# Will this change to a Trainium2 kernel pass its check?

The kernel runs 3 model parts in a row (cnx2, whispe, mpt1b) on the 8 cores of one Trainium2 chip. It is written with Tile and Bass and kept as a source tree under src/, which a build step joins into one file. The check builds it, runs it in the instruction-level simulator with the race detector on, and compares the outputs with a reference. The source before the change passes.

## The change

~~~diff
--- a/src/common/norm.py
+++ b/src/common/norm.py
@@ -11,7 +11,7 @@
     m = L.pool.mark(nc.gpsimd.tensor_tensor(rs[:], rs[:], power, ALU.pow))
     s.last(L.pool, rs, g.t["power"])
     return m
-def pair_norm(g, s, key, src, z, src_tensor, eps, after=(), keep=None):
+def pair_norm(g, s, key, src, z, src_tensor, eps, after=(), keep=None, meanwhile=None):
     t, L, nc = g.t, g.lanes, g.nc
     act, dve = L.act, L.dve
     st, mv, rs = (t[n + key] for n in ("st", "mv", "rs"))
@@ -26,7 +26,10 @@
         m_k = (act.mark(nc.scalar.copy(keep[:], src)),)
         s.done(m_k[0], keep, src_tensor)
     dve.wait(dve.mark(nc.vector.bn_aggr(mv[:], st[:])))
-    dve.wait(inverse_deviation(g, s, rs, mv[:, 1:2], eps, t["power"][:, 0:1]), *m_k)
+    m_r = inverse_deviation(g, s, rs, mv[:, 1:2], eps, t["power"][:, 0:1])
+    if meanwhile:
+        meanwhile()
+    dve.wait(m_r, *m_k)
     m = dve.mark(nc.vector.tensor_scalar(z[:], src if keep is None else keep[:], mv[:, 0:1], rs[:, 0:1], ALU.subtract, ALU.mult))
     s.done(m, st, mv, rs, z, src_tensor, *([keep] if m_k else []))
     return m, m_k
--- a/src/mpt1b/fold.py
+++ b/src/mpt1b/fold.py
@@ -1,8 +1,8 @@
 from src.common.consts import ALU
-def fold(g, s, n, alone):
+def fold(g, s, n, alone=False, tiles=range(8)):
     t, L, nc = g.t, g.lanes, g.nc
     w, cols = t[f"w{n}3"], t["cols3"]
-    for k in range(8):
+    for k in tiles:
         if alone:
             first = L.dve.mark(nc.vector.tensor_scalar_mul(w[:, k, :], w[:, k, :], cols[:, k:k + 1]))
         else:
--- a/src/mpt1b/plan.py
+++ b/src/mpt1b/plan.py
@@ -13,7 +13,7 @@
     "S3": ("s1", 4352, [128, 128], F32), "T3": ("s1", 4864, [128, 129], F32), "P3": ("s1", 5408, [128, 128], BF),
     "D3": ("s1", 5920, [128, 128], BF), "mix3": ("s1", 6176, [128, 128], BF), "pT3": ("s1", 11584, [128, 2, 64, 2], BF),
     "o3": ("s1", 6432, [128, 128], BF), "y1r": ("s1", 6944, [128, 1024], BF), "y2": ("s1", 8992, [128, 1024], BF),
-    "rows3": ("const", 7424, [16, 128], BF), "mx3": ("s1", 11520, [128, 1], F32), "sm3": ("s1", 11552, [128, 1], F32),
+    "rows3": ("const", 7424, [16, 128], BF), "mxT": ("s1", 11520, [128, 1], F32), "smT": ("s1", 11552, [128, 1], F32),
 }
 ARRIVALS = ("rmix3", "ry2")
 
--- a/src/mpt1b/scores.py
+++ b/src/mpt1b/scores.py
@@ -4,7 +4,7 @@
 def scores(g, s, b_s, b_t):
     t, L, nc = g.t, g.lanes, g.nc
     pe, act, dve, pool = L.all
-    S, T, P, D, mx, sm = (t[n] for n in ("S3", "T3", "P3", "D3", "mx3", "sm3"))
+    S, T, P, D, mx, sm = (t[n] for n in ("S3", "T3", "P3", "D3", "mxT", "smT"))
     caches = [t[f"KT{c}"] for c in range(8)]
     for h in range(2):
         for b in range(64):
--- a/src/schedule.py
+++ b/src/schedule.py
@@ -49,19 +49,19 @@
         fold(g, s)
         columns(g, s, t["rows2"], config2.N_COLS, b[0], t["cols2"])
     st.issue("load.residual", load1.residual(g), queue=g.nc.scalar)
-    st.issue("load.K0", g.K[:4], after=[t["h12"]])
+    st.issue("load.K0", g.K[:4] + load2.qkv_weights(g), after=[t["h12"]])
     consts.selections(g.nc, t, L)
     qkv3.slope_bias(g)
     with L.section("cnx2.up") as s:
         mix3.clear_weights(g, s)
         grn.sizes(g, s, up(g, s))
     grn.send(g)
+    st.issue("load.wq", g.w3[:1] + g.K[4:6])
     with L.section("cnx2.gap2") as s:
         flip(g, s, 0)
         flip(g, s, 1)
         columns(g, s, t["rows3"], 16, b[1], t["cols3"])
-        warm(g, s, 4, b[7], t["wup1a"])
-    st.issue("load.qkv", load2.qkv_weights(g) + g.K[4:6], after=[t["allp1"]])
+        warm(g, s, 4, b[7], t["wdn1"])
     for c in range(3):
         with L.section(f"cnx2.down{c}") as s:
             ready = None
@@ -70,7 +70,7 @@
                 act_table(g, ACT.Exp)
             down1.down(g, s, c, ready)
         down1.send(g, c)
-    st.issue("load.K6", g.K[6:] + g.wo2[:1], sent=[t["yp12"]])
+    st.issue("load.K6", g.K[6:7], sent=[t["yp12"]])
     with L.section("cnx2.owned") as s:
         down1.down(g, s, 3, only=0)
         m = merge(g, s, False, b[6])
@@ -89,8 +89,9 @@
         down1.down(g, s, 3, only=1, ring="down1 rest")
         for c in range(2, 7):
             flip(g, s, c)
+        fold3(g, s, "q")
     down1.send(g, 3)
-    st.issue("load.o2", g.wo2[1:], sent=[t["hs2b"]])
+    st.issue("load.o2", g.wo2, sent=[t["hs2b"]])
     a = g.attention = Attention(g)
     with L.section("whispe.first") as s:
         m_q, m_k, m_v = qkv(g, s)
@@ -99,56 +100,80 @@
         a.soft(s, 0)
         a.scores(s, 1)
         a.scores(s, 2, m_v)
-        a.weigh(s, 0)
+        a.norm(s, 0)
+        a.turn(s, 0)
         a.largest(s, 1)
         a.value(s, 0, m_v)
         a.keep(s, 0)
     a.send_first()
     g.root.collect("y0", t["y0"], 4)
-    st.issue("load.w3", g.mlp2 + g.w3, after=[t["rmixA"]])
+    st.issue("load.w3", g.mlp2 + g.w3[1:2] + g.K[7:] + g.w3[2:], after=[t["rmixA"]])
 def first_rows(g):
     t, b, st, L, a = g.t, g.banks, g.stream, g.lanes, g.attention
     with L.section("whispe.attend") as s:
         a.soft(s, 1)
         a.largest(s, 2)
         a.scores(s, 3)
-        for q in range(1, 7):
+        for q in (1, 2):
+            a.norm(s, q)
+            a.turn(s, q)
             a.soft(s, q + 1)
-            a.weigh(s, q)
-            if q < 6:
-                a.largest(s, q + 2)
-            if q > 1:
-                a.value(s, q - 1)
-            if q < 5:
-                a.scores(s, q + 3)
-            if q > 2:
-                a.keep(s, q - 2)
-            if q == 4:
-                m_o = oproj(g, s, True, b[0])
-        m_z, m_k = pair_norm(g, s, "_A", b[0][:], t["zA"], b[0], config2.EPS, [m_o], keep=t["x2A"])
+            a.largest(s, q + 2)
+            if q == 1:
+                a.scores(s, 4)
+        a.value(s, 1)
+        m_o = oproj(g, s, True, b[0])
+        a.soft(s, 4)
+        a.norm(s, 3)
+        a.norm(s, 4)
+        a.turn(s, 3)
+        a.scores(s, 5)
+        m_z, m_k = pair_norm(g, s, "_A", b[0][:], t["zA"], b[0], config2.EPS, [m_o], keep=t["x2A"], meanwhile=lambda: a.largest(s, 5))
+        a.turn(s, 4)
+        a.value(s, 2)
+        a.soft(s, 5)
+        a.scores(s, 6)
+        a.keep(s, 1)
+        a.largest(s, 6)
+        to_channels(g, s, t["zA"], pair_blocks, (b[0], b[2]), [((t["hAa"], t["hAb"]), t["cols2"], config2.COL_GM, config2.COL_BM)], ([m_z, *m_k], [m_z, a.marks["exp", 5]]))
+        a.scores(s, 7)
+        a.soft(s, 6)
+        a.largest(s, 7)
+        a.soft(s, 7)
         act_table(g, ACT.Gelu_apprx_tanh)
-        a.weigh(s, 7)
+        a.norm(s, 5)
+        a.norm(s, 6)
+        a.value(s, 3)
+        a.keep(s, 2)
+        a.norm(s, 7)
+        m = mlp_first.up(g, s, b[0])
+        a.turn(s, 5)
+        a.value(s, 4)
+        a.turn(s, 6)
+        a.keep(s, 3)
+        a.keep(s, 4)
+        mlp_first.down(g, s, b[2:4], m, a.marks["exp", 7], a.marks["exp", 6])
+    mlp_first.send(g)
+    with L.section("whispe.attend2") as s:
+        a.value(s, 5)
+        a.turn(s, 7)
         a.value(s, 6)
         a.keep(s, 5)
-        to_channels(g, s, t["zA"], pair_blocks, (b[0], b[2]), [((t["hAa"], t["hAb"]), t["cols2"], config2.COL_GM, config2.COL_BM)], ([m_z, *m_k], [m_z, a.marks["exp", 5]]))
         a.value(s, 7)
         a.keep(s, 6)
         a.keep(s, 7)
     a.send()
-    with L.section("whispe.mlpA") as s:
-        fold3(g, s, "q", True)
-        mlp_first.up_down(g, s, b[0], b[2:4])
-    mlp_first.send(g)
     st.issue("load.V0", g.V[:2], after=[t["rypAb"]])
 def own_rows(g):
     t, b, st, L = g.t, g.banks, g.stream, g.lanes
     with L.section("whispe.owned") as s:
-        fold3(g, s, "k", False)
-        oproj(g, s, False, b[4])
+        fold3(g, s, "k", tiles=range(4))
         mlp_first.owned(g, s, b[0])
     mlp_first.send_owned(g)
     with L.section("whispe.normB") as s:
-        m, _ = pair_norm(g, s, "_B", b[4][:], t["zB"], b[4], config2.EPS, keep=t["x2B"])
+        fold3(g, s, "k", tiles=range(4, 8))
+        m = oproj(g, s, False, b[4])
+        m, _ = pair_norm(g, s, "_B", b[4][:], t["zB"], b[4], config2.EPS, [m], keep=t["x2B"])
         merge(g, s, True, b[7])
         to_mlp = t["zB"], pair_blocks, (b[5], b[6]), [((t["hsBa"], t["hsBb"]), t["cols2"], config2.COL_GM, config2.COL_BM)], ([m], [m])
         to_channels(g, s, *to_mlp, chunks=(0,))
@@ -169,7 +194,7 @@
         qkv3.queries(g, s, b[0], m)
     g.root.collect("y0B", t["y0B"], 4)
     with L.section("mpt1b.scores") as s:
-        m_w = fold3(g, s, "v", False)
+        m_w = fold3(g, s, "v")
         m = scores(g, s, b[1], b[2])
         m = *m, qkv3.values(g, s, b[3], m_w)
         act_table(g, ACT.Gelu_apprx_tanh)
--- a/src/whispe/attend.py
+++ b/src/whispe/attend.py
@@ -1,13 +1,13 @@
 from src.common import softmax
 from src.common.consts import ALU, BF
 from src.common.order import Ring
-from src.whispe.config import COL_V
+from src.whispe.config import AHEAD, COL_V
 class Attention:
     def __init__(self, g):
         b, t = g.banks, g.t
         self.g, self.marks = g, {}
         self.score = Ring(b[3], b[4], b[2])
-        self.weight = Ring(*((t[f"P{i}"], t[f"mx{i}"], t[f"sm{i}"]) for i in range(2)))
+        self.weight = Ring(*((t[f"Pw{i}"], t[f"mx{i}"], t[f"sm{i}"]) for i in range(AHEAD)))
         self.turned = Ring((b[5], t["PT0"]), (b[6], t["PT1"]))
         self.out = Ring(b[7], b[1])
         self.slot = {}
@@ -31,16 +31,19 @@
         self.score.give(at, m)
         s.done(m, P, mx, sm, bank)
     def credit_of(self, q):
-        return [self.marks[k, q - 2] for k in ("norm", "T") if (k, q - 2) in self.marks]
-    def weigh(self, s, q):
+        return [self.marks[k, q - AHEAD] for k in ("norm", "T") if (k, q - AHEAD) in self.marks]
+    def norm(self, s, q):
+        dve = self.g.lanes.dve
+        at, (P, mx, sm) = self.slot["P", q]
+        softmax.inverse(self.g, sm, self.marks["exp", q])
+        m = self.marks["norm", q] = dve.mark(self.g.nc.vector.tensor_scalar_mul(P[:], P[:], sm[:, 0:1]))
+        s.done(m, P, sm)
+    def turn(self, s, q):
         t, L, nc = self.g.t, self.g.lanes, self.g.nc
         pe, act, dve, pool = L.all
         at, (P, mx, sm) = self.slot["P", q]
-        softmax.inverse(self.g, sm, self.marks["exp", q])
-        m = self.marks["norm", q] = dve.mark(nc.vector.tensor_scalar_mul(P[:], P[:], sm[:, 0:1]))
-        s.done(m, P, sm)
         turn, (bank, PT) = self.slot["PT", q] = self.turned.take(pe)
-        pe.wait(m)
+        pe.wait(self.marks["norm", q])
         ps = bank[:].bitcast(BF)
         for k in range(4):
             m = nc.tensor.transpose(ps[:, k * 128:(k + 1) * 128], P[:, k * 128:(k + 1) * 128], t["ident"][:])
--- a/src/whispe/config.py
+++ b/src/whispe/config.py
@@ -1,5 +1,6 @@
 EPS = 1e-5
 SCALE = 0.125
+AHEAD = 4
 CHUNKS = ((0, 1), (2,), (3,))
 COL_GA, COL_BA, COL_GM, COL_BM, COL_Q, COL_K, COL_V, COL_UP = 0, 8, 16, 24, 32, 33, 34, 35
 COL_UP1, COL_GRN1 = 39, 43
--- a/src/whispe/mlp_first.py
+++ b/src/whispe/mlp_first.py
@@ -1,17 +1,22 @@
 from src.common.consts import ACT, ALU
 from src.whispe.config import ROW_UP, tile_of
-def up_down(g, s, b_up, downs):
+def up(g, s, bank):
     t, L, nc = g.t, g.lanes, g.nc
-    pe, act, dve, pool = L.all
     for m in range(4):
-        out, cols = b_up[:, 64 * m:64 * m + 64], slice(128 * m, 128 * m + 128)
+        out, cols = bank[:, 64 * m:64 * m + 64], slice(128 * m, 128 * m + 128)
         nc.tensor.matmul(out, t["brows"][:, cols], t["pick"][:, ROW_UP, :], start=True, stop=False)
         for kk in range(8):
             mm = nc.tensor.matmul(out, t["wup2"][:, tile_of(kk), cols], t["hA" + "ab"[kk // 4]][:, kk % 4, :], start=False, stop=(kk == 7))
-    act.wait(pe.mark(mm))
-    m = act.mark(nc.scalar.activation(t["hidA"][:].rearrange("p m q -> p (m q)"), b_up[:, :256], ACT.Gelu_apprx_tanh))
-    s.done(m, t["hidA"], b_up)
-    pe.wait(m)
+    mm = L.pe.mark(mm)
+    s.done(mm, *(t[n] for n in ("brows", "pick", "wup2", "hAa", "hAb")), bank)
+    L.act.wait(mm)
+    m = L.act.mark(nc.scalar.activation(t["hidA"][:].rearrange("p m q -> p (m q)"), bank[:, :256], ACT.Gelu_apprx_tanh))
+    s.done(m, t["hidA"], bank)
+    return m
+def down(g, s, downs, *after):
+    t, L, nc = g.t, g.lanes, g.nc
+    pe, act, dve, pool = L.all
+    pe.wait(*after)
     for c, (lane, copy) in enumerate(((dve, nc.vector.tensor_copy), (act, nc.scalar.copy))):
         for m in range(4):
             for h in range(2):
@@ -19,7 +24,7 @@
                 mm = nc.tensor.matmul(downs[c][64 * h:64 * h + 64, :256], t["hidA"][:, m, :], t["wdn2"][:, m, at:at + 256], start=(m == 0), stop=(m == 3))
         lane.wait(pe.mark(mm))
         s.done(lane.mark(copy(t["ypA" + "ab"[c]][:], downs[c][:, :256])), t["ypA" + "ab"[c]], downs[c])
-    s.last(pe, *(t[n] for n in ("brows", "pick", "wup2", "hAa", "hAb", "hidA", "wdn2")), b_up, *downs)
+    s.last(pe, t["hidA"], t["wdn2"], *downs)
 def send(g):
     t = g.t
     for c in "ab":
--- a/src/whispe/plan.py
+++ b/src/whispe/plan.py
@@ -14,7 +14,7 @@
     "z2": ("s2", 2048, [128, 512], BF), "zA": ("s2", 3072, [128, 512], BF), "zB": ("s2", 2048, [128, 512], BF),
     "hs2a": ("s2", 4096, [128, 4, 64], BF), "hs2b": ("s2", 4608, [128, 4, 64], BF),
     "qT": ("s2", 5120, [128, 512], BF), "kT": ("s2", 6144, [128, 512], BF), "v2": ("s2", 7168, [128, 4, 128], BF),
-    "P0": ("s2", 8192, [128, 512], BF), "P1": ("s2", 9216, [128, 512], BF),
+    **{f"Pw{i}": ("s2", at, [128, 512], BF) for i, at in enumerate((8192, 9216, 19072, 20096))},
     "PT0": ("s2", 10240, [128, 4, 128], BF), "PT1": ("s2", 11264, [128, 4, 128], BF),
     "mixA": ("s2", 12288, [128, 64], BF), "mixT": ("s2", 12416, [128, 8, 4, 16], BF), "x2A": ("s2", 13440, [128, 512], F32),
     "hAa": ("s2", 15488, [128, 4, 64], BF), "hAb": ("s2", 16000, [128, 4, 64], BF), "hidA": ("s2", 16512, [128, 4, 64], BF),
@@ -22,7 +22,7 @@
     "x2B": ("s2", 19072, [128, 512], F32), "hsBa": ("s2", 21120, [128, 4, 64], BF), "hsBb": ("s2", 21632, [128, 4, 64], BF),
     "y10": ("s2", 22144, [128, 512], BF), "y11": ("s2", 2048, [128, 512], BF),
     **{n: (*where, F32) for n, where in stats_plan(("_2", "_A", "_3", "_B"), "s2", 23168).items()},
-    **{n: ("s2", 23680 + 32 * i, [128, 1], F32) for i, n in enumerate(("mx0", "mx1", "sm0", "sm1"))},
+    **{f"{n}{2 * r + i}": (region, at + 64 * j + 32 * i, [128, 1], F32) for r, (region, at) in enumerate((("s2", 23680), ("s1", 12160))) for j, n in enumerate(("mx", "sm")) for i in range(2)},
 }
 ARRIVALS = ("h2a", "h2b", "hma", "hmb", "yA", "rmixA", "rmix", "rypAa", "rypAb", "rsA", "yr20", "yr21", "yr22")
 
~~~

## Review

The change moves whispe attention work and loads, adds two slots to the weight ring, and renames some tiles. Which order of sections, loads, waits and sends does src/schedule.py set before the change, in lines 1 to 80?

~~~text
$ cat -n src/schedule.py | sed -n '1,80p'
1	from src.cnx2 import down as down1, grn, load as load1, norm as norm1
2	from src.cnx2.conv import conv
3	from src.cnx2.fold import fold
4	from src.cnx2.merge import merge
5	from src.cnx2.up import up
6	from src.common import consts
7	from src.common.consts import ACT
8	from src.common.norm import pair_norm
9	from src.common.order import Ring
10	from src.common.transpose import columns, pair_blocks, to_channels
11	from src.common.warm import act_table, warm
12	from src.mpt1b import config as config3, load as load3, mix as mix3, out as out3, qkv as qkv3
13	from src.mpt1b.cache import flip
14	from src.mpt1b.fold import fold as fold3
15	from src.mpt1b.scores import scores
16	from src.whispe import config as config2, load as load2, mlp, mlp_first
17	from src.whispe.attend import Attention
18	from src.whispe.oproj import oproj
19	from src.whispe.qkv import qkv
20	def run(g):
21	    b = g.banks
22	    g.rings = {"flip": Ring(*b[3:7]), "late": Ring(b[3], b[7]), "down1": Ring(*b[0:6]), "down1 rest": Ring(b[1], b[2]), "down2": Ring(*(b[i] for i in (2, 4, 5, 7, 0, 3, 6)))}
23	    begin(g)
24	    layer_1(g)
25	    enter_whispe(g)
26	    first_rows(g)
27	    own_rows(g)
28	    next_token(g)
29	    end(g)
30	def begin(g):
31	    nc, t, st = g.nc, g.t, g.stream
32	    st.issue("load.window", load1.window(g))
33	    st.issue("load.vectors1", load1.vectors(g), queue=nc.scalar)
34	    consts.identities(nc, t, g.lanes)
35	    with g.lanes.section("begin.warm") as s:
36	        warm(g, s, 3, g.banks[5], t["brows"], by="ones")
37	    st.issue("load.up1", load1.up_weights(g))
38	    g.K, g.V = load3.cache(g, "K"), load3.cache(g, "V")
39	    g.wo2, g.mlp2, g.w3 = load2.out_weights(g), load2.mlp(g), load3.weights(g)
40	    st.issue("load.down1", load1.down_weights(g) + load2.vectors(g) + load2.bias_rows(g) + load3.vectors(g))
41	def layer_1(g):
42	    t, b, st, L = g.t, g.banks, g.stream, g.lanes
43	    with L.section("cnx2.rows") as s:
44	        act_table(g, ACT.Gelu_apprx_tanh)
45	        norm1.channels(g, s, norm1.norm(g, s, conv(g, s)))
46	    norm1.send(g)
47	    with L.section("cnx2.gap") as s:
48	        warm(g, s, 14, b[7], t["wup1a"])
49	        fold(g, s)
50	        columns(g, s, t["rows2"], config2.N_COLS, b[0], t["cols2"])
51	    st.issue("load.residual", load1.residual(g), queue=g.nc.scalar)
52	    st.issue("load.K0", g.K[:4], after=[t["h12"]])
53	    consts.selections(g.nc, t, L)
54	    qkv3.slope_bias(g)
55	    with L.section("cnx2.up") as s:
56	        mix3.clear_weights(g, s)
57	        grn.sizes(g, s, up(g, s))
58	    grn.send(g)
59	    with L.section("cnx2.gap2") as s:
60	        flip(g, s, 0)
61	        flip(g, s, 1)
62	        columns(g, s, t["rows3"], 16, b[1], t["cols3"])
63	        warm(g, s, 4, b[7], t["wup1a"])
64	    st.issue("load.qkv", load2.qkv_weights(g) + g.K[4:6], after=[t["allp1"]])
65	    for c in range(3):
66	        with L.section(f"cnx2.down{c}") as s:
67	            ready = None
68	            if c == 0:
69	                ready = grn.scale(g, s)
70	                act_table(g, ACT.Exp)
71	            down1.down(g, s, c, ready)
72	        down1.send(g, c)
73	    st.issue("load.K6", g.K[6:] + g.wo2[:1], sent=[t["yp12"]])
74	    with L.section("cnx2.owned") as s:
75	        down1.down(g, s, 3, only=0)
76	        m = merge(g, s, False, b[6])
77	        m, _ = pair_norm(g, s, "_2", b[6][:], t["z2"], b[6], config2.EPS, [m], keep=t["y0"])
78	        to_whispe = t["z2"], pair_blocks, (b[7], b[0]), [((t["hs2a"], t["hs2b"]), t["cols2"], config2.COL_GA, config2.COL_BA)], ([m], [m])
79	        to_channels(g, s, *to_whispe, chunks=(0,))
80	    with L.section("cnx2.owned2") as s:
~~~

src/schedule.py continues past line 80. Which order of attention, first MLP, owned rows and mpt1b sections follows in lines 81 to 160, before the change?

~~~text
$ cat -n src/schedule.py | sed -n '81,160p'
81	        to_channels(g, s, *to_whispe, chunks=(1,))
82	def enter_whispe(g):
83	    t, b, st, L = g.t, g.banks, g.stream, g.lanes
84	    for c in "ab":
85	        g.ex.gather(t["h2" + c][:], t["hs2" + c][:], "R p k c -> S p R k c", alone=(c == "b"))
86	    for h in range(2):
87	        g.ex.gather(t["yA"][:, h, :], t["y0"][64 * h:64 * h + 16, :], "R i c -> S (R i) c")
88	    with L.section("whispe.gap") as s:
89	        down1.down(g, s, 3, only=1, ring="down1 rest")
90	        for c in range(2, 7):
91	            flip(g, s, c)
92	    down1.send(g, 3)
93	    st.issue("load.o2", g.wo2[1:], sent=[t["hs2b"]])
94	    a = g.attention = Attention(g)
95	    with L.section("whispe.first") as s:
96	        m_q, m_k, m_v = qkv(g, s)
97	        a.scores(s, 0, m_q, m_k)
98	        a.largest(s, 0)
99	        a.soft(s, 0)
100	        a.scores(s, 1)
101	        a.scores(s, 2, m_v)
102	        a.weigh(s, 0)
103	        a.largest(s, 1)
104	        a.value(s, 0, m_v)
105	        a.keep(s, 0)
106	    a.send_first()
107	    g.root.collect("y0", t["y0"], 4)
108	    st.issue("load.w3", g.mlp2 + g.w3, after=[t["rmixA"]])
109	def first_rows(g):
110	    t, b, st, L, a = g.t, g.banks, g.stream, g.lanes, g.attention
111	    with L.section("whispe.attend") as s:
112	        a.soft(s, 1)
113	        a.largest(s, 2)
114	        a.scores(s, 3)
115	        for q in range(1, 7):
116	            a.soft(s, q + 1)
117	            a.weigh(s, q)
118	            if q < 6:
119	                a.largest(s, q + 2)
120	            if q > 1:
121	                a.value(s, q - 1)
122	            if q < 5:
123	                a.scores(s, q + 3)
124	            if q > 2:
125	                a.keep(s, q - 2)
126	            if q == 4:
127	                m_o = oproj(g, s, True, b[0])
128	        m_z, m_k = pair_norm(g, s, "_A", b[0][:], t["zA"], b[0], config2.EPS, [m_o], keep=t["x2A"])
129	        act_table(g, ACT.Gelu_apprx_tanh)
130	        a.weigh(s, 7)
131	        a.value(s, 6)
132	        a.keep(s, 5)
133	        to_channels(g, s, t["zA"], pair_blocks, (b[0], b[2]), [((t["hAa"], t["hAb"]), t["cols2"], config2.COL_GM, config2.COL_BM)], ([m_z, *m_k], [m_z, a.marks["exp", 5]]))
134	        a.value(s, 7)
135	        a.keep(s, 6)
136	        a.keep(s, 7)
137	    a.send()
138	    with L.section("whispe.mlpA") as s:
139	        fold3(g, s, "q", True)
140	        mlp_first.up_down(g, s, b[0], b[2:4])
141	    mlp_first.send(g)
142	    st.issue("load.V0", g.V[:2], after=[t["rypAb"]])
143	def own_rows(g):
144	    t, b, st, L = g.t, g.banks, g.stream, g.lanes
145	    with L.section("whispe.owned") as s:
146	        fold3(g, s, "k", False)
147	        oproj(g, s, False, b[4])
148	        mlp_first.owned(g, s, b[0])
149	    mlp_first.send_owned(g)
150	    with L.section("whispe.normB") as s:
151	        m, _ = pair_norm(g, s, "_B", b[4][:], t["zB"], b[4], config2.EPS, keep=t["x2B"])
152	        merge(g, s, True, b[7])
153	        to_mlp = t["zB"], pair_blocks, (b[5], b[6]), [((t["hsBa"], t["hsBb"]), t["cols2"], config2.COL_GM, config2.COL_BM)], ([m], [m])
154	        to_channels(g, s, *to_mlp, chunks=(0,))
155	    with L.section("whispe.normB2") as s:
156	        to_channels(g, s, *to_mlp, chunks=(1,))
157	    for c in "ab":
158	        g.ex.gather(t["hm" + c][:], t["hsB" + c][:], "R p k c -> S p R k c")
159	    with L.section("mpt1b.gap") as s:
160	        act_table(g, ACT.Exp)
~~~

The schedule imports Ring from src/common/order.py, a name that suggests lanes, rings and waits. How do mark, wait, last, done, take and give order engines there?

~~~text
$ cat -n src/common/order.py | sed -n '1,59p'
1	from contextlib import contextmanager
2	class Lane:
3	    def __init__(self, tc, engine, name):
4	        self.engine, self.sem, self.n, self.base = engine, tc.alloc_semaphore(name), 0, 0
5	    def mark(self, inst):
6	        inst.then_inc(self.sem, 1)
7	        self.n += 1
8	        return self, self.n
9	    def wait(self, *marks):
10	        need = {}
11	        for lane, n in marks:
12	            need[lane] = max(n, need.get(lane, 0))
13	        for lane, n in need.items():
14	            if n > lane.base:
15	                self.engine.wait_ge(lane.sem, n - lane.base)
16	class Ring:
17	    def __init__(self, *slots):
18	        self.slots, self.credits, self.n = slots, [()] * len(slots), 0
19	    def take(self, lane):
20	        at = self.n % len(self.slots)
21	        self.n += 1
22	        lane.wait(*self.credits[at])
23	        return at, self.slots[at]
24	    def give(self, at, *marks):
25	        self.credits[at] = marks
26	class Section:
27	    def __init__(self, settled):
28	        self.table, self.tail, self.settled, self.read = {}, [], settled, {}
29	    def done(self, mark, *tensors):
30	        lane, n = mark
31	        self.read.update({id(t): t for t in tensors if id(t) in self.settled})
32	        tensors = [t for t in tensors if id(t) not in self.settled]
33	        if tensors:
34	            self.table.setdefault((lane.sem, n - lane.base), []).extend(t[:] for t in tensors)
35	    def last(self, lane, *tensors):
36	        self.tail.append((lane, tensors))
37	class Lanes:
38	    def __init__(self, tc):
39	        nc = tc.nc
40	        self.tc = tc
41	        self.pe, self.act, self.dve, self.pool = (
42	            Lane(tc, e, n) for e, n in ((nc.tensor, "pe"), (nc.scalar, "act"), (nc.vector, "dve"), (nc.gpsimd, "pool")))
43	        self.all = (self.pe, self.act, self.dve, self.pool)
44	        self.settled = set()
45	    def settle(self, *tensors):
46	        self.settled |= {id(t) for t in tensors}
47	    @contextmanager
48	    def section(self, name):
49	        s = Section(self.settled)
50	        with self.tc.tile_critical(name=name, done=s.table):
51	            yield s
52	            for lane, tensors in s.tail:
53	                s.done((lane, lane.n), *tensors)
54	            used = [lane for lane in self.all if lane.n > lane.base]
55	            for lane in used:
56	                s.table.setdefault((lane.sem, lane.n - lane.base), [])
57	            s.table.setdefault((used[0].sem, 1), []).extend(t[:] for t in s.read.values())
58	        for lane in self.all:
59	            lane.base = lane.n
~~~

Section.done maps semaphore counts to tensors. Which waits do scores, largest, soft, weigh, value and keep make in the old src/whispe/attend.py?

~~~text
$ cat -n src/whispe/attend.py | sed -n '1,80p'
1	from src.common import softmax
2	from src.common.consts import ALU, BF
3	from src.common.order import Ring
4	from src.whispe.config import COL_V
5	class Attention:
6	    def __init__(self, g):
7	        b, t = g.banks, g.t
8	        self.g, self.marks = g, {}
9	        self.score = Ring(b[3], b[4], b[2])
10	        self.weight = Ring(*((t[f"P{i}"], t[f"mx{i}"], t[f"sm{i}"]) for i in range(2)))
11	        self.turned = Ring((b[5], t["PT0"]), (b[6], t["PT1"]))
12	        self.out = Ring(b[7], b[1])
13	        self.slot = {}
14	    def scores(self, s, q, *after):
15	        t, L, nc = self.g.t, self.g.lanes, self.g.nc
16	        at, bank = self.slot["S", q] = self.score.take(L.pe)
17	        L.pe.wait(*after)
18	        for h in range(2):
19	            hp = slice(64 * h, 64 * h + 64)
20	            m = nc.tensor.matmul(bank[hp, :], t["qT"][hp, 64 * q:64 * q + 64], t["kT"][hp, :], start=True, stop=True)
21	        m = self.marks["S", q] = L.pe.mark(m)
22	        s.done(m, t["qT"], t["kT"], bank)
23	    def largest(self, s, q):
24	        at, (P, mx, sm) = self.slot["P", q] = self.weight.take(self.g.lanes.dve)
25	        bank = self.slot["S", q][1]
26	        m = self.marks["max", q] = softmax.largest(self.g, mx, bank[:], self.marks["S", q])
27	        s.done(m, mx, bank)
28	    def soft(self, s, q):
29	        (at, bank), (_, (P, mx, sm)) = self.slot["S", q], self.slot["P", q]
30	        m = self.marks["exp", q] = softmax.exponentials(self.g, P, bank[:], mx, sm, self.marks["max", q], *self.credit_of(q))
31	        self.score.give(at, m)
32	        s.done(m, P, mx, sm, bank)
33	    def credit_of(self, q):
34	        return [self.marks[k, q - 2] for k in ("norm", "T") if (k, q - 2) in self.marks]
35	    def weigh(self, s, q):
36	        t, L, nc = self.g.t, self.g.lanes, self.g.nc
37	        pe, act, dve, pool = L.all
38	        at, (P, mx, sm) = self.slot["P", q]
39	        softmax.inverse(self.g, sm, self.marks["exp", q])
40	        m = self.marks["norm", q] = dve.mark(nc.vector.tensor_scalar_mul(P[:], P[:], sm[:, 0:1]))
41	        s.done(m, P, sm)
42	        turn, (bank, PT) = self.slot["PT", q] = self.turned.take(pe)
43	        pe.wait(m)
44	        ps = bank[:].bitcast(BF)
45	        for k in range(4):
46	            m = nc.tensor.transpose(ps[:, k * 128:(k + 1) * 128], P[:, k * 128:(k + 1) * 128], t["ident"][:])
47	        m = self.marks["T", q] = pe.mark(m)
48	        self.weight.give(at, self.marks["exp", q])
49	        s.done(m, P, t["ident"], bank)
50	        act.wait(m, *([self.marks["PV", q - 2]] if ("PV", q - 2) in self.marks else []))
51	        m = self.marks["PT", q] = act.mark(nc.scalar.copy(PT[:].rearrange("p k q -> p (k q)"), ps[:, :512]))
52	        self.turned.give(turn, m)
53	        s.done(m, PT, bank)
54	    def value(self, s, q, *after):
55	        t, L, nc = self.g.t, self.g.lanes, self.g.nc
56	        PT = self.slot["PT", q][1][1]
57	        at, out = self.slot["O", q] = self.out.take(L.pe)
58	        L.pe.wait(self.marks["PT", q], *after)
59	        for h in range(2):
60	            hp = slice(64 * h, 64 * h + 64)
61	            for k in range(4):
62	                m = nc.tensor.matmul(out[hp, :64], t["v2"][:, k, hp], PT[:, k, hp], start=(k == 0), stop=(k == 3))
63	        m = self.marks["PV", q] = L.pe.mark(m)
64	        s.done(m, PT, t["v2"], out)
65	    def keep(self, s, q):
66	        t, L, nc = self.g.t, self.g.lanes, self.g.nc
67	        (at, out), bias = self.slot["O", q], t["cols2"][:, COL_V:COL_V + 1]
68	        L.dve.wait(self.marks["PV", q])
69	        if q == 0:
70	            s.done(L.dve.mark(nc.vector.tensor_scalar(t["mixA"][:], out[:, :64], bias, None, ALU.add)), t["mixA"])
71	        dst = t["mixT"][:, 4 * (q % 2):4 * (q % 2) + 4, q // 2, :]
72	        m = L.dve.mark(nc.vector.tensor_scalar(dst, out[:, :64].rearrange("p (r i) -> p r i", i=16), bias, None, ALU.add))
73	        self.out.give(at, m)
74	        s.done(m, t["mixT"], out, t["cols2"])
75	    def send_first(self):
76	        t = self.g.t
77	        self.g.ex.gather(t["rmixA"][:], t["mixA"][:], "R p q -> S p R q", alone=True)
78	    def send(self):
79	        t = self.g.t
80	        self.g.ex.scatter(t["rmix"][:], t["mixT"][:].rearrange("p s t i -> p (s t i)"), "R p (S c) -> S p R c")
~~~

Which tiles of src/whispe/plan.py lie at s2 19072 to 21120 beside the new Pw2 and Pw3, and which bytes do the others hold?

~~~text
$ cat -n src/whispe/plan.py | sed -n '1,27p'
1	from src.common.consts import BF, F32
2	from src.common.norm import stats_plan
3	from src.whispe.config import CHUNKS
4	PLAN = {
5	    "wqkv2": ("wb", 0, [128, 3, 8, 128], BF), "wo2a": ("wb", 6144, [128, 4, 1024], BF), "wo2b": ("wb", 14336, [128, 4, 1024], BF),
6	    "wup2": ("wb", 22528, [128, 8, 512], BF), "wdn2": ("wb", 30720, [128, 4, 1024], BF),
7	    **{f"{n}2{c}": ("wb", at + 2048 * tiles[0], [128, len(tiles), 1024], BF) for n, at in (("yp", 6144), ("yr", 14336)) for c, tiles in enumerate(CHUNKS)},
8	    "h2a": ("h1", 0, [128, 8, 4, 64], BF), "h2b": ("h1", 4096, [128, 8, 4, 64], BF),
9	    "hma": ("h1", 0, [128, 8, 4, 64], BF), "hmb": ("h1", 4096, [128, 8, 4, 64], BF),
10	    "yA": ("h1", 8192, [128, 2, 512], BF), "rmixA": ("h1", 10240, [128, 8, 64], BF), "rmix": ("h1", 11264, [128, 8, 64], BF),
11	    "rypAa": ("hd", 4096, [128, 256], BF), "rypAb": ("hd", 4608, [128, 256], BF), "rsA": ("hd", 5120, [128, 512], BF),
12	    "hid2": ("d", 8192, [128, 4, 512], BF),
13	    "rows2": ("s1", 12288, [48, 128], BF),
14	    "z2": ("s2", 2048, [128, 512], BF), "zA": ("s2", 3072, [128, 512], BF), "zB": ("s2", 2048, [128, 512], BF),
15	    "hs2a": ("s2", 4096, [128, 4, 64], BF), "hs2b": ("s2", 4608, [128, 4, 64], BF),
16	    "qT": ("s2", 5120, [128, 512], BF), "kT": ("s2", 6144, [128, 512], BF), "v2": ("s2", 7168, [128, 4, 128], BF),
17	    "P0": ("s2", 8192, [128, 512], BF), "P1": ("s2", 9216, [128, 512], BF),
18	    "PT0": ("s2", 10240, [128, 4, 128], BF), "PT1": ("s2", 11264, [128, 4, 128], BF),
19	    "mixA": ("s2", 12288, [128, 64], BF), "mixT": ("s2", 12416, [128, 8, 4, 16], BF), "x2A": ("s2", 13440, [128, 512], F32),
20	    "hAa": ("s2", 15488, [128, 4, 64], BF), "hAb": ("s2", 16000, [128, 4, 64], BF), "hidA": ("s2", 16512, [128, 4, 64], BF),
21	    "ypAa": ("s2", 17024, [128, 256], BF), "ypAb": ("s2", 17536, [128, 256], BF), "sA": ("s2", 17024, [16, 512], BF), "y1A": ("s2", 18048, [128, 512], BF),
22	    "x2B": ("s2", 19072, [128, 512], F32), "hsBa": ("s2", 21120, [128, 4, 64], BF), "hsBb": ("s2", 21632, [128, 4, 64], BF),
23	    "y10": ("s2", 22144, [128, 512], BF), "y11": ("s2", 2048, [128, 512], BF),
24	    **{n: (*where, F32) for n, where in stats_plan(("_2", "_A", "_3", "_B"), "s2", 23168).items()},
25	    **{n: ("s2", 23680 + 32 * i, [128, 1], F32) for i, n in enumerate(("mx0", "mx1", "sm0", "sm1"))},
26	}
27	ARRIVALS = ("h2a", "h2b", "hma", "hmb", "yA", "rmixA", "rmix", "rypAa", "rypAb", "rsA", "yr20", "yr21", "yr22")
~~~

The change splits up_down of src/whispe/mlp_first.py into up and down. Which tiles and lines does the old function wait for, mark and declare, and what do owned and send do after it?

~~~text
$ cat -n src/whispe/mlp_first.py | sed -n '1,43p'
1	from src.common.consts import ACT, ALU
2	from src.whispe.config import ROW_UP, tile_of
3	def up_down(g, s, b_up, downs):
4	    t, L, nc = g.t, g.lanes, g.nc
5	    pe, act, dve, pool = L.all
6	    for m in range(4):
7	        out, cols = b_up[:, 64 * m:64 * m + 64], slice(128 * m, 128 * m + 128)
8	        nc.tensor.matmul(out, t["brows"][:, cols], t["pick"][:, ROW_UP, :], start=True, stop=False)
9	        for kk in range(8):
10	            mm = nc.tensor.matmul(out, t["wup2"][:, tile_of(kk), cols], t["hA" + "ab"[kk // 4]][:, kk % 4, :], start=False, stop=(kk == 7))
11	    act.wait(pe.mark(mm))
12	    m = act.mark(nc.scalar.activation(t["hidA"][:].rearrange("p m q -> p (m q)"), b_up[:, :256], ACT.Gelu_apprx_tanh))
13	    s.done(m, t["hidA"], b_up)
14	    pe.wait(m)
15	    for c, (lane, copy) in enumerate(((dve, nc.vector.tensor_copy), (act, nc.scalar.copy))):
16	        for m in range(4):
17	            for h in range(2):
18	                at = 512 * h + 256 * c
19	                mm = nc.tensor.matmul(downs[c][64 * h:64 * h + 64, :256], t["hidA"][:, m, :], t["wdn2"][:, m, at:at + 256], start=(m == 0), stop=(m == 3))
20	        lane.wait(pe.mark(mm))
21	        s.done(lane.mark(copy(t["ypA" + "ab"[c]][:], downs[c][:, :256])), t["ypA" + "ab"[c]], downs[c])
22	    s.last(pe, *(t[n] for n in ("brows", "pick", "wup2", "hAa", "hAb", "hidA", "wdn2")), b_up, *downs)
23	def send(g):
24	    t = g.t
25	    for c in "ab":
26	        g.ex.scatter(t["rypA" + c][:], t["ypA" + c][:], "R (h S i) c -> S (R h i) c", sizes={"h": 2, "i": 8})
27	def owned(g, s, bank):
28	    t, L, nc = g.t, g.lanes, g.nc
29	    for h in range(2):
30	        nc.tensor.matmul(bank[:16, :], t["halves"][:, h, :], t["brows"][:, 512 * h:512 * h + 512], start=(h == 0), stop=False)
31	    for c in range(2):
32	        m = nc.tensor.matmul(bank[:16, 256 * c:256 * c + 256], t["sel"][:, 0, :16], t["rypA" + "ab"[c]][:], start=False, stop=(c == 1))
33	    m = L.pe.mark(m)
34	    s.done(m, t["halves"], t["brows"], t["sel"], t["rypAa"], t["rypAb"], bank)
35	    L.dve.wait(m)
36	    s.done(L.dve.mark(nc.vector.tensor_copy(t["sA"][:], bank[:16, :])), t["sA"], bank)
37	def send_owned(g):
38	    g.ex.gather(g.t["rsA"][:], g.t["sA"][:], "R (h i) c -> S (h R i) c", sizes={"h": 2})
39	def total(g, s):
40	    t, L, nc = g.t, g.lanes, g.nc
41	    m = L.dve.mark(nc.vector.tensor_tensor(t["y1A"][:], t["rsA"][:], t["x2A"][:], ALU.add))
42	    s.done(m, t["y1A"], t["rsA"], t["x2A"])
43	    return m
~~~

The change moves to_channels of zA ahead of the last scores. Which waits and banks does to_channels in src/common/transpose.py take, and which marks does it declare for them?

~~~text
$ cat -n src/common/transpose.py | sed -n '1,39p'
1	from src.common.consts import ACT, ALU, BF
2	def row_blocks(c, rows):
3	    return rows, [(128 * (4 * c + i), [(rows * i, i, 4 * c + i)]) for i in range(4)]
4	def pair_blocks(c):
5	    return 64, [(128 * (2 * c + j), [(128 * j + 64 * h, 2 * j + h, 4 * h + 2 * c + j) for h in range(2)]) for j in range(2)]
6	def to_channels(g, s, z, blocks, banks, sets, after, chunks=(0, 1), holds=None):
7	    t, L, nc = g.t, g.lanes, g.nc
8	    for c in chunks:
9	        lane = (L.dve, L.act)[c]
10	        width, parts = blocks(c)
11	        n, ps, m = z.shape[0], banks[c][:].bitcast(BF), None
12	        L.pe.wait(*after[c])
13	        for at, pieces in parts:
14	            first = pieces[0][0]
15	            m = nc.tensor.transpose(ps[:, first:first + n], z[:, at:at + 128], t["ident"][:n, :n])
16	        lane.wait(L.pe.mark(m))
17	        for outs, cols, gain, bias in sets:
18	            for _, pieces in parts:
19	                for off, place, k in pieces:
20	                    out, src, gk = outs[c][:, place], ps[:, off:off + width], cols[:, gain + k:gain + k + 1]
21	                    if len(out.shape) == 3:
22	                        src = src.rearrange("p (c i) -> p c i", i=out.shape[-1])
23	                    bk = None if bias is None else cols[:, bias + k:bias + k + 1]
24	                    if c == 0:
25	                        m = nc.vector.tensor_scalar_mul(out, src, gk) if bk is None else nc.vector.tensor_scalar(out, src, gk, bk, ALU.mult, ALU.add)
26	                    else:
27	                        m = nc.scalar.mul(out, src, gk) if bk is None else nc.scalar.activation(out, src, ACT.Identity, bias=bk, scale=gk)
28	            s.done(lane.mark(m), *(holds or [outs[c]]), banks[c], cols)
29	    s.last(L.pe, z, t["ident"], *(banks[c] for c in chunks))
30	def columns(g, s, rows, n, bank, cols):
31	    t, L, nc = g.t, g.lanes, g.nc
32	    ps = bank[:].bitcast(BF)
33	    m = L.pe.mark(nc.tensor.transpose(ps[:, :n], rows[:n, :], t["ident"][:n, :n]))
34	    s.done(m, rows, t["ident"], bank)
35	    L.dve.wait(m)
36	    m = L.dve.mark(nc.vector.tensor_copy(cols[:, :n], ps[:, :n]))
37	    s.done(m, bank, cols)
38	    L.settle(cols)
39	    return m
~~~

Hazards now: hAa, hAb and bank b0 after to_channels, as up waits for nothing there; Pw2/Pw3 on x2B bytes; new mx and sm in s1; weight ring credits. In the attend.py lines, PE waits for norm in weigh, for ring credits of exp, PT and keep, for PT in value, and for marks passed in. Which docs pages describe tile_critical, its done table, and what is tracked inside the block?

~~~text
$ grep -rnE 'tile_critical|critical section|done table' docs
(library or docs, not printed)
~~~

The weight ring hands over P, mx and sm on exp credits; soft also waits for norm and T through credit_of. Which engine does each step of src/common/softmax.py use, and does inverse wait for the exponentials on the engine that runs it?

~~~text
$ cat -n src/common/softmax.py | sed -n '1,11p'
1	from src.common.consts import ACT, AX
2	def largest(g, mx, src, *after):
3	    g.lanes.dve.wait(*after)
4	    return g.lanes.dve.mark(g.nc.vector.reduce_max(mx[:], src, axis=AX.X, negate=True))
5	def exponentials(g, out, src, mx, total, *after):
6	    g.lanes.act.wait(*after)
7	    return g.lanes.act.mark(g.nc.scalar.activation(out[:], src, ACT.Exp, bias=mx[:, 0:1], accum_out=total[:]))
8	def inverse(g, total, *after):
9	    dve = g.lanes.dve
10	    dve.wait(*after)
11	    dve.wait(dve.mark(g.nc.vector.reciprocal(total[:], total[:])))
~~~

The softmax lines put largest and inverse on DVE and exponentials on ACT. Line 118 of the Tile page says that Tile puts no waits among a section body's own instructions. turn(4) also precedes value(2), so PT0 loses its PV wait. What does that page say of done= and of the waits in a section body?

~~~text
$ cat -n docs/trainium-docs/programming-models/02-tile.md | sed -n '114,175p'
(library or docs, not printed)
~~~

The diff puts mx2, mx3, sm2 and sm3 into region s1 at 12160 to 12256. Which lines of src/ place tiles in s1 or wb, or still name the renamed P0, P1, mx3 or sm3 tiles?

~~~text
$ grep -rnE '"s1"|"wb"|place_all|"P[0-9]"|f"P\{|"mx|"sm[0-9]|up_down|weigh\(|PLAN' src
src/mpt1b/mix.py:14:            m = nc.tensor.transpose(ps[hp, 64 * q:64 * q + 64], t["P3"][hp, 64 * q:64 * q + 64], t["ident"][hp, hp])
src/mpt1b/mix.py:16:    s.done(m, t["P3"], t["ident"], b_p)
src/mpt1b/plan.py:3:PLAN = {
src/mpt1b/plan.py:10:    "z3": ("s1", 0, [128, 512], BF),
src/mpt1b/plan.py:11:    "h3a": ("s1", 1024, [128, 4, 64], BF), "h3b": ("s1", 1536, [128, 4, 64], BF),
src/mpt1b/plan.py:12:    "qT3": ("s1", 3072, [128, 128], BF), "prod3": ("s1", 3328, [128, 128], F32), "vT3": ("s1", 3840, [128, 128], F32),
src/mpt1b/plan.py:13:    "S3": ("s1", 4352, [128, 128], F32), "T3": ("s1", 4864, [128, 129], F32), "P3": ("s1", 5408, [128, 128], BF),
src/mpt1b/plan.py:14:    "D3": ("s1", 5920, [128, 128], BF), "mix3": ("s1", 6176, [128, 128], BF), "pT3": ("s1", 11584, [128, 2, 64, 2], BF),
src/mpt1b/plan.py:15:    "o3": ("s1", 6432, [128, 128], BF), "y1r": ("s1", 6944, [128, 1024], BF), "y2": ("s1", 8992, [128, 1024], BF),
src/mpt1b/plan.py:16:    "rows3": ("const", 7424, [16, 128], BF), "mx3": ("s1", 11520, [128, 1], F32), "sm3": ("s1", 11552, [128, 1], F32),
src/mpt1b/scores.py:7:    S, T, P, D, mx, sm = (t[n] for n in ("S3", "T3", "P3", "D3", "mx3", "sm3"))
src/main.py:27:        for plan in (consts.PLAN, plan1.PLAN, plan2.PLAN, plan3.PLAN, root.PLAN):
src/main.py:28:            t.update(arena.place_all(plan))
src/cnx2/plan.py:3:PLAN = {
src/cnx2/plan.py:9:    "xT0": ("s1", 0, [128, 4, 102], BF), "xT1": ("s1", 832, [128, 4, 102], BF), "z1": ("s1", 1664, [96, 1024], BF),
src/cnx2/plan.py:10:    "hs1": ("s1", 3712, [128, OWN // ROWS, 8, ROWS], BF),
src/cnx2/plan.py:11:    "xr1": ("s1", 5248, [96, 1024], BF), "ls1": ("s1", 7296, [128, 1024], BF),
src/cnx2/plan.py:12:    "rows1": ("s1", 9344, [72, 128], BF), "move": ("s1", 9600, [128, 102], BF), "move32": ("s1", 11040, [128, 102], F32),
src/cnx2/plan.py:13:    "junk1": ("s1", 9856, [128, 256], BF),
src/cnx2/plan.py:14:    "st1": ("s1", 10624, [96, 2, 6], F32), "mv1": ("s1", 10688, [96, 2], F32), "rs1": ("s1", 10720, [96, 1], F32),
src/cnx2/plan.py:15:    "nm1": ("s1", 10752, [96, 1], F32), "sq1": ("s1", 12096, [128, 12], F32), "size1": ("s1", 10816, [128, 4], F32),
src/cnx2/plan.py:16:    "part1": ("s1", 10848, [128, 1], F32), "allp1": ("s1", 10880, [128, 8], F32), "tot1": ("s1", 10912, [128, 4], F32),
src/cnx2/plan.py:17:    "inv1": ("s1", 10944, [128, 1], F32), "sc1": ("s1", 10976, [128, 4], F32), "gs1": ("s1", 11008, [128, 4], F32),
src/schedule.py:102:        a.weigh(s, 0)
src/schedule.py:117:            a.weigh(s, q)
src/schedule.py:130:        a.weigh(s, 7)
src/schedule.py:140:        mlp_first.up_down(g, s, b[0], b[2:4])
src/common/arena.py:7:    ("wb", 38912),
src/common/arena.py:14:    ("s1", 12544),
src/common/arena.py:33:    def place_all(self, plan):
src/common/root.py:5:PLAN = {"land_y10": ("kt", 0, [128, 2, 1024], BF), "land_y11": ("kt", 4096, [128, 2, 1024], BF)}
src/common/root.py:6:ARRIVALS = tuple(PLAN)
src/common/consts.py:9:PLAN = {
src/whispe/plan.py:4:PLAN = {
src/whispe/plan.py:5:    "wqkv2": ("wb", 0, [128, 3, 8, 128], BF), "wo2a": ("wb", 6144, [128, 4, 1024], BF), "wo2b": ("wb", 14336, [128, 4, 1024], BF),
src/whispe/plan.py:6:    "wup2": ("wb", 22528, [128, 8, 512], BF), "wdn2": ("wb", 30720, [128, 4, 1024], BF),
src/whispe/plan.py:7:    **{f"{n}2{c}": ("wb", at + 2048 * tiles[0], [128, len(tiles), 1024], BF) for n, at in (("yp", 6144), ("yr", 14336)) for c, tiles in enumerate(CHUNKS)},
src/whispe/plan.py:13:    "rows2": ("s1", 12288, [48, 128], BF),
src/whispe/plan.py:17:    "P0": ("s2", 8192, [128, 512], BF), "P1": ("s2", 9216, [128, 512], BF),
src/whispe/plan.py:25:    **{n: ("s2", 23680 + 32 * i, [128, 1], F32) for i, n in enumerate(("mx0", "mx1", "sm0", "sm1"))},
(43 lines in all)
~~~

The mx2, mx3, sm2 and sm3 tiles at s1 12160 to 12260 are clear of sq1 and pT3 by the printed plans. Two openings stand: up without a wait on hAa and hAb, and turn(4) ahead of value(2) on PT0. The attend.py lines show act.wait taking PV of q-2 just if the mark exists already, and up reads hAa at a point in the PE stream that waits just for exp, keep and PT marks made earlier. Does the run of the changed kernel report the unordered accesses to PT0, hAa, hAb or b0?

## Verdict

1. The change moves the first MLP's up and down into section whispe.attend, which already held turns, scores and the zA transposition. By the Tile page, Tile puts no waits among a body's own instructions; the kernel orders them across engines with Lane.wait.
2. PT0: Ring turned alternates PT0 and PT1. The change calls turn(4) before value(2). attend.py line 50 adds PV q-2 only if that mark exists; PV 2 does not exist yet. The ACT copy of PT4 into PT0 therefore waits for T 4 alone, while the value(2) matmuls, behind T 4 on PE, read PT0 after waiting for PT 2. Nothing orders that write and that read. Before, value(q-1) ran after weigh(q), so PV 2 stood before weigh(4).
3. hAa, hAb and b0: to_channels writes hAa on DVE and hAb on ACT, reading b0 and b2. The new up has no pe.wait. PE waits after the transposes are exp 4 (scores 7), keep 1 and PT 3 (value 3), all marked earlier. Before, the section edge before whispe.mlpA ordered this.
4. Closed: weight ring credits, since norm and turn of q-4 precede soft(q); s1 12160 to 12260 lies between sq1, ending at 12144, and rows2 at 12288; Pw2 and Pw3 against x2B are aliases in separate sections, ordered by Tile.
5. Open: load queue order was not fully followed; a hang there looks unlikely, as marks inside sections always precede their waits.
6. Weightiest: PT0 and hA races.

Forecast: data race.

## The check

~~~text
tile_stack_cnx2_whispe_mpt1b.py: 40 modules, 1367 lines
E   concourse.bass_interp.WorkerRaceCondition: Worker process crashed during simulation: 1 (exit code 1), 2 (exit code 1), 3 (exit code 1), 4 (exit code 1), 5 (exit code 1), 6 (exit code 1), 7 (exit code 1)
E   Worker 1 raised bass_rust.RaceCondition: Single-core race (core 0)
E   WRITE(timed_kernel/PT0_189) without proper synchronization with prior op READ(timed_kernel/PT0_189) which is PE instruction #536, but this WRITE is only synchronized with PE instructions through #535.
E   Prior Instruction I-1858 :  PE Matmult wait:S[act]>=68 out=[dt.float32@bank7_set:[[512, 64], [1, 64]]] in=[dt.bfloat16@timed_kernel/PT0_189_set:[[512, 128], [1, 64]], dt.bfloat16@timed_kernel/v2_184_set:[[512, 128], [1, 64]]] start_tensor_calc=True stop_tensor_calc=False tile_size=(128, 64) tile_position=(0, 0)  layer=timed_kernel
E   Current Instruction I-1856 : ACT TensorCopy wait:S[pe]>=72 out=[dt.bfloat16@timed_kernel/PT0_189_set:[[512, 128], [1, 512]]] in=[dt.bfloat16@bank5_set:[[1024, 128], [1, 512]]]  update:S[act]++1 layer=timed_kernel
E   Prior READ AP: PhysicalAccessPattern(ap=[[512, 128], [1, 64]], offset=0, dtype=dt.bfloat16, dynamic_ap_info=None, memref='timed_kernel/PT0_189', memsetref='timed_kernel/PT0_189_set', shape_register=None, bass_ap=None)
E   Current WRITE AP: PhysicalAccessPattern(ap=[[512, 128], [1, 512]], offset=0, dtype=dt.bfloat16, dynamic_ap_info=None, memref='timed_kernel/PT0_189', memsetref='timed_kernel/PT0_189_set', shape_register=None, bass_ap=None)
E   Shadow view of prior READ:1050
E   Shadow view of current WRITE:1049
E   Prior Instruction Traceback:
E     File "test_sim_stack_cnx2_whispe_mpt1b.py", line 1161, in test_tile_stack_cnx2_whispe_mpt1b
E       _rtest()
E     File "test_sim_stack_cnx2_whispe_mpt1b.py", line 867, in test_tile_stack_cnx2_whispe_mpt1b
E       _ret = tile_stack_cnx2_whispe_mpt1b_kernel(tc, ins, outs)
E     File "src/main.py:37, in tile_stack_cnx2_whispe_mpt1b_kernel
E       schedule__run(g)
E     File "src/schedule.py:26, in schedule__run
E       schedule__first_rows(g)
E     File "src/schedule.py:133, in schedule__first_rows
E       a.value(s, 2)
E     File "src/whispe/attend.py:65, in value
E       m = nc.tensor.matmul(out[hp, :64], t["v2"][:, k, hp], PT[:, k, hp], start=(k == 0), stop=(k == 3))
E   Current Instruction Traceback:
E     File "test_sim_stack_cnx2_whispe_mpt1b.py", line 1161, in test_tile_stack_cnx2_whispe_mpt1b
E       _rtest()
E     File "test_sim_stack_cnx2_whispe_mpt1b.py", line 867, in test_tile_stack_cnx2_whispe_mpt1b
E       _ret = tile_stack_cnx2_whispe_mpt1b_kernel(tc, ins, outs)
E     File "src/main.py:37, in tile_stack_cnx2_whispe_mpt1b_kernel
E       schedule__run(g)
E     File "src/schedule.py:26, in schedule__run
E       schedule__first_rows(g)
E     File "src/schedule.py:132, in schedule__first_rows
E       a.turn(s, 4)
E     File "src/whispe/attend.py:54, in turn
E       m = self.marks["PT", q] = act.mark(nc.scalar.copy(PT[:].rearrange("p k q -> p (k q)"), ps[:, :512]))
E   caused by RuntimeError: in instruction I-1856: OpDebugInfo(OpDebugInfoData { op_name: None, tensorizer_id: None, filename: Some("tile_stack_cnx2_whispe_mpt1b.py"), lineno: Some(560), bass_funcname: Some("whispe_attend__Attention.turn"), kernel_name: Some("test_tile_stack_cnx2_whispe_mpt1b:timed_kernel"), 
E   (The other workers' errors are in this exception's `raised`, and on stderr.)
1 failed
~~~

## Finding the cause

The output names turn(4) at line 132 writing PT0 on ACT and value(2) at line 133 reading it on PE, as the forecast weighed. What exact order does the changed src/schedule.py give from oproj to mlp_first.down, so that the same hazard and the wait of up can be checked?

~~~text
$ cat -n src/schedule.py | sed -n '110,168p'
110	    st.issue("load.w3", g.mlp2 + g.w3[1:2] + g.K[7:] + g.w3[2:], after=[t["rmixA"]])
111	def first_rows(g):
112	    t, b, st, L, a = g.t, g.banks, g.stream, g.lanes, g.attention
113	    with L.section("whispe.attend") as s:
114	        a.soft(s, 1)
115	        a.largest(s, 2)
116	        a.scores(s, 3)
117	        for q in (1, 2):
118	            a.norm(s, q)
119	            a.turn(s, q)
120	            a.soft(s, q + 1)
121	            a.largest(s, q + 2)
122	            if q == 1:
123	                a.scores(s, 4)
124	        a.value(s, 1)
125	        m_o = oproj(g, s, True, b[0])
126	        a.soft(s, 4)
127	        a.norm(s, 3)
128	        a.norm(s, 4)
129	        a.turn(s, 3)
130	        a.scores(s, 5)
131	        m_z, m_k = pair_norm(g, s, "_A", b[0][:], t["zA"], b[0], config2.EPS, [m_o], keep=t["x2A"], meanwhile=lambda: a.largest(s, 5))
132	        a.turn(s, 4)
133	        a.value(s, 2)
134	        a.soft(s, 5)
135	        a.scores(s, 6)
136	        a.keep(s, 1)
137	        a.largest(s, 6)
138	        to_channels(g, s, t["zA"], pair_blocks, (b[0], b[2]), [((t["hAa"], t["hAb"]), t["cols2"], config2.COL_GM, config2.COL_BM)], ([m_z, *m_k], [m_z, a.marks["exp", 5]]))
139	        a.scores(s, 7)
140	        a.soft(s, 6)
141	        a.largest(s, 7)
142	        a.soft(s, 7)
143	        act_table(g, ACT.Gelu_apprx_tanh)
144	        a.norm(s, 5)
145	        a.norm(s, 6)
146	        a.value(s, 3)
147	        a.keep(s, 2)
148	        a.norm(s, 7)
149	        m = mlp_first.up(g, s, b[0])
150	        a.turn(s, 5)
151	        a.value(s, 4)
152	        a.turn(s, 6)
153	        a.keep(s, 3)
154	        a.keep(s, 4)
155	        mlp_first.down(g, s, b[2:4], m, a.marks["exp", 7], a.marks["exp", 6])
156	    mlp_first.send(g)
157	    with L.section("whispe.attend2") as s:
158	        a.value(s, 5)
159	        a.turn(s, 7)
160	        a.value(s, 6)
161	        a.keep(s, 5)
162	        a.value(s, 7)
163	        a.keep(s, 6)
164	        a.keep(s, 7)
165	    a.send()
166	    st.issue("load.V0", g.V[:2], after=[t["rypAb"]])
167	def own_rows(g):
168	    t, b, st, L = g.t, g.banks, g.stream, g.lanes
~~~

The output of the run does not mention hAa or hAb, since it ended at PT0; up is likely to be unordered behind to_channels as well. Which callers of to_channels exist, and does any use a returned value?

~~~text
$ grep -rnE 'to_channels\(' src
src/cnx2/norm.py:25:    to_channels(g, s, t["z1"], lambda c: row_blocks(c, OWN), g.banks[3:5], sets, after, holds=[t["hs1"]])
src/schedule.py:79:        to_channels(g, s, *to_whispe, chunks=(0,))
src/schedule.py:81:        to_channels(g, s, *to_whispe, chunks=(1,))
src/schedule.py:138:        to_channels(g, s, t["zA"], pair_blocks, (b[0], b[2]), [((t["hAa"], t["hAb"]), t["cols2"], config2.COL_GM, config2.COL_BM)], ([m_z, *m_k], [m_z, a.marks["exp", 5]]))
src/schedule.py:179:        to_channels(g, s, *to_mlp, chunks=(0,))
src/schedule.py:181:        to_channels(g, s, *to_mlp, chunks=(1,))
src/common/transpose.py:6:def to_channels(g, s, z, blocks, banks, sets, after, chunks=(0, 1), holds=None):
~~~

The change's text for up contained no pe.wait. Does src/whispe/mlp_first.py as it now stands hold any wait on PE before the matmuls that read hAa and hAb?

~~~text
$ cat -n src/whispe/mlp_first.py | sed -n '1,32p'
1	from src.common.consts import ACT, ALU
2	from src.whispe.config import ROW_UP, tile_of
3	def up(g, s, bank):
4	    t, L, nc = g.t, g.lanes, g.nc
5	    for m in range(4):
6	        out, cols = bank[:, 64 * m:64 * m + 64], slice(128 * m, 128 * m + 128)
7	        nc.tensor.matmul(out, t["brows"][:, cols], t["pick"][:, ROW_UP, :], start=True, stop=False)
8	        for kk in range(8):
9	            mm = nc.tensor.matmul(out, t["wup2"][:, tile_of(kk), cols], t["hA" + "ab"[kk // 4]][:, kk % 4, :], start=False, stop=(kk == 7))
10	    mm = L.pe.mark(mm)
11	    s.done(mm, *(t[n] for n in ("brows", "pick", "wup2", "hAa", "hAb")), bank)
12	    L.act.wait(mm)
13	    m = L.act.mark(nc.scalar.activation(t["hidA"][:].rearrange("p m q -> p (m q)"), bank[:, :256], ACT.Gelu_apprx_tanh))
14	    s.done(m, t["hidA"], bank)
15	    return m
16	def down(g, s, downs, *after):
17	    t, L, nc = g.t, g.lanes, g.nc
18	    pe, act, dve, pool = L.all
19	    pe.wait(*after)
20	    for c, (lane, copy) in enumerate(((dve, nc.vector.tensor_copy), (act, nc.scalar.copy))):
21	        for m in range(4):
22	            for h in range(2):
23	                at = 512 * h + 256 * c
24	                mm = nc.tensor.matmul(downs[c][64 * h:64 * h + 64, :256], t["hidA"][:, m, :], t["wdn2"][:, m, at:at + 256], start=(m == 0), stop=(m == 3))
25	        lane.wait(pe.mark(mm))
26	        s.done(lane.mark(copy(t["ypA" + "ab"[c]][:], downs[c][:, :256])), t["ypA" + "ab"[c]], downs[c])
27	    s.last(pe, t["hidA"], t["wdn2"], *downs)
28	def send(g):
29	    t = g.t
30	    for c in "ab":
31	        g.ex.scatter(t["rypA" + c][:], t["ypA" + c][:], "R (h S i) c -> S (R h i) c", sizes={"h": 2, "i": 8})
32	def owned(g, s, bank):
~~~

The run's traceback gives line 54 of src/whispe/attend.py for the copy into PT0. Which line of the changed file adds the wait for PV of q-2, and which waits does value take?

~~~text
$ cat -n src/whispe/attend.py | sed -n '33,78p'
33	    def credit_of(self, q):
34	        return [self.marks[k, q - AHEAD] for k in ("norm", "T") if (k, q - AHEAD) in self.marks]
35	    def norm(self, s, q):
36	        dve = self.g.lanes.dve
37	        at, (P, mx, sm) = self.slot["P", q]
38	        softmax.inverse(self.g, sm, self.marks["exp", q])
39	        m = self.marks["norm", q] = dve.mark(self.g.nc.vector.tensor_scalar_mul(P[:], P[:], sm[:, 0:1]))
40	        s.done(m, P, sm)
41	    def turn(self, s, q):
42	        t, L, nc = self.g.t, self.g.lanes, self.g.nc
43	        pe, act, dve, pool = L.all
44	        at, (P, mx, sm) = self.slot["P", q]
45	        turn, (bank, PT) = self.slot["PT", q] = self.turned.take(pe)
46	        pe.wait(self.marks["norm", q])
47	        ps = bank[:].bitcast(BF)
48	        for k in range(4):
49	            m = nc.tensor.transpose(ps[:, k * 128:(k + 1) * 128], P[:, k * 128:(k + 1) * 128], t["ident"][:])
50	        m = self.marks["T", q] = pe.mark(m)
51	        self.weight.give(at, self.marks["exp", q])
52	        s.done(m, P, t["ident"], bank)
53	        act.wait(m, *([self.marks["PV", q - 2]] if ("PV", q - 2) in self.marks else []))
54	        m = self.marks["PT", q] = act.mark(nc.scalar.copy(PT[:].rearrange("p k q -> p (k q)"), ps[:, :512]))
55	        self.turned.give(turn, m)
56	        s.done(m, PT, bank)
57	    def value(self, s, q, *after):
58	        t, L, nc = self.g.t, self.g.lanes, self.g.nc
59	        PT = self.slot["PT", q][1][1]
60	        at, out = self.slot["O", q] = self.out.take(L.pe)
61	        L.pe.wait(self.marks["PT", q], *after)
62	        for h in range(2):
63	            hp = slice(64 * h, 64 * h + 64)
64	            for k in range(4):
65	                m = nc.tensor.matmul(out[hp, :64], t["v2"][:, k, hp], PT[:, k, hp], start=(k == 0), stop=(k == 3))
66	        m = self.marks["PV", q] = L.pe.mark(m)
67	        s.done(m, PT, t["v2"], out)
68	    def keep(self, s, q):
69	        t, L, nc = self.g.t, self.g.lanes, self.g.nc
70	        (at, out), bias = self.slot["O", q], t["cols2"][:, COL_V:COL_V + 1]
71	        L.dve.wait(self.marks["PV", q])
72	        if q == 0:
73	            s.done(L.dve.mark(nc.vector.tensor_scalar(t["mixA"][:], out[:, :64], bias, None, ALU.add)), t["mixA"])
74	        dst = t["mixT"][:, 4 * (q % 2):4 * (q % 2) + 4, q // 2, :]
75	        m = L.dve.mark(nc.vector.tensor_scalar(dst, out[:, :64].rearrange("p (r i) -> p r i", i=16), bias, None, ALU.add))
76	        self.out.give(at, m)
77	        s.done(m, t["mixT"], out, t["cols2"])
78	    def send_first(self):
~~~

The lines showed that line 53 of attend.py skips the PV wait when value(q-2) has not been called, and that lines 132 and 133 of schedule.py call turn(4) before value(2). They also showed no pe.wait in up. Does putting value(2) ahead of turn(4) clear the PT0 report, and does up's missing wait on hAa, hAb and b0 then show in the output?

The message names a WRITE of PT0 by the ACT TensorCopy of turn (attend.py line 54, schedule.py line 132) that is not synchronized with the PE matmul READ of PT0 in value(2) (attend.py line 65, schedule.py line 133). PT0 serves queries 0, 2, 4 and 6. Line 53 of attend.py adds the wait for mark PV of q-2 just if that mark exists. The change calls turn(4) before value(2), so the mark PV 2 is absent and the copy waits for T 4 alone: PE through instruction 535, while the read is 536. The copy of query 4 can thus overwrite PT0 while value(2) still has to read query 2. In the old order value(q-1) came after weigh(q), so PV 2 existed before weigh(4).

~~~diff
--- a/src/schedule.py
+++ b/src/schedule.py
@@ -129,8 +129,8 @@
         a.turn(s, 3)
         a.scores(s, 5)
         m_z, m_k = pair_norm(g, s, "_A", b[0][:], t["zA"], b[0], config2.EPS, [m_o], keep=t["x2A"], meanwhile=lambda: a.largest(s, 5))
+        a.value(s, 2)
         a.turn(s, 4)
-        a.value(s, 2)
         a.soft(s, 5)
         a.scores(s, 6)
         a.keep(s, 1)
~~~

The PT0 report should go away, since turn(4) now waits for PV 2. A pass is doubtful: up in mlp_first.py still reads hAa and hAb and writes b0 without waiting for the DVE and ACT work of to_channels, so a further race report on hAa, hAb or bank0 is likely.

~~~text
tile_stack_cnx2_whispe_mpt1b.py: 40 modules, 1367 lines
E   concourse.bass_interp.WorkerFailure: Worker process crashed during simulation: 1 (exit code 1), 2 (exit code 1), 3 (exit code 1), 4 (exit code 1), 5 (exit code 1), 6 (exit code 1), 7 (exit code 1), 8 (exit code 1)
E   Worker 1 raised RuntimeError: Attempt to read data for sbuf tensor timed_kernel/hAa_194 (id: 107) accessed memory that's uninitialized [len(self.mem_ids) = 188]
E   caused by RuntimeError: in instruction I-1933: OpDebugInfo(OpDebugInfoData { op_name: None, tensorizer_id: None, filename: Some("tile_stack_cnx2_whispe_mpt1b.py"), lineno: Some(952), bass_funcname: Some("whispe_mlp_first__up"), kernel_name: Some("test_tile_stack_cnx2_whispe_mpt1b:timed_kernel"), 
E   (The other workers' errors are in this exception's `raised`, and on stderr.)
1 failed
~~~

The PT0 report did not return, and the output now shows that up reads hAa before anything was written there, which answers that its missing wait does show. Does handing the DVE and ACT marks of to_channels to up as PE waits clear the hAa report, and does the rest of the run then pass?

The message names a read of uninitialized hAa in up of src/whispe/mlp_first.py. to_channels at line 138 of schedule.py lets DVE write hAa and ACT write hAb out of b0 and b2, but hands no marks back. up, line 149, starts matmuls on PE with no pe.wait. The PE waits between the transposes and up are exp 4 in scores(7), and keep 1 and PT 3 in value(3); these marks were made before to_channels, so PE can reach the matmuls first and read hAa unwritten; hAb and b0 are unguarded in the same way. Before the change up_down stood in a later section, whispe.mlpA, and Tile ordered its reads of hAa and hAb behind the earlier section's writes of these tiles. The change moved up into section whispe.attend, where Tile adds no wait between instructions.

~~~diff
--- a/src/common/transpose.py
+++ b/src/common/transpose.py
@@ -5,6 +5,7 @@
     return 64, [(128 * (2 * c + j), [(128 * j + 64 * h, 2 * j + h, 4 * h + 2 * c + j) for h in range(2)]) for j in range(2)]
 def to_channels(g, s, z, blocks, banks, sets, after, chunks=(0, 1), holds=None):
     t, L, nc = g.t, g.lanes, g.nc
+    marks = []
     for c in chunks:
         lane = (L.dve, L.act)[c]
         width, parts = blocks(c)
@@ -25,8 +26,10 @@
                         m = nc.vector.tensor_scalar_mul(out, src, gk) if bk is None else nc.vector.tensor_scalar(out, src, gk, bk, ALU.mult, ALU.add)
                     else:
                         m = nc.scalar.mul(out, src, gk) if bk is None else nc.scalar.activation(out, src, ACT.Identity, bias=bk, scale=gk)
-            s.done(lane.mark(m), *(holds or [outs[c]]), banks[c], cols)
+            marks.append(lane.mark(m))
+            s.done(marks[-1], *(holds or [outs[c]]), banks[c], cols)
     s.last(L.pe, z, t["ident"], *(banks[c] for c in chunks))
+    return marks
 def columns(g, s, rows, n, bank, cols):
     t, L, nc = g.t, g.lanes, g.nc
     ps = bank[:].bitcast(BF)
--- a/src/schedule.py
+++ b/src/schedule.py
@@ -135,7 +135,7 @@
         a.scores(s, 6)
         a.keep(s, 1)
         a.largest(s, 6)
-        to_channels(g, s, t["zA"], pair_blocks, (b[0], b[2]), [((t["hAa"], t["hAb"]), t["cols2"], config2.COL_GM, config2.COL_BM)], ([m_z, *m_k], [m_z, a.marks["exp", 5]]))
+        m_h = to_channels(g, s, t["zA"], pair_blocks, (b[0], b[2]), [((t["hAa"], t["hAb"]), t["cols2"], config2.COL_GM, config2.COL_BM)], ([m_z, *m_k], [m_z, a.marks["exp", 5]]))
         a.scores(s, 7)
         a.soft(s, 6)
         a.largest(s, 7)
@@ -146,7 +146,7 @@
         a.value(s, 3)
         a.keep(s, 2)
         a.norm(s, 7)
-        m = mlp_first.up(g, s, b[0])
+        m = mlp_first.up(g, s, b[0], *m_h)
         a.turn(s, 5)
         a.value(s, 4)
         a.turn(s, 6)
--- a/src/whispe/mlp_first.py
+++ b/src/whispe/mlp_first.py
@@ -1,7 +1,8 @@
 from src.common.consts import ACT, ALU
 from src.whispe.config import ROW_UP, tile_of
-def up(g, s, bank):
+def up(g, s, bank, *after):
     t, L, nc = g.t, g.lanes, g.nc
+    L.pe.wait(*after)
     for m in range(4):
         out, cols = bank[:, 64 * m:64 * m + 64], slice(128 * m, 128 * m + 128)
         nc.tensor.matmul(out, t["brows"][:, cols], t["pick"][:, ROW_UP, :], start=True, stop=False)
~~~

The hAa report should go away, because PE waits for the DVE mark of hAa and the ACT mark of hAb before the first matmul of up. No cycle can arise, since both marks are made earlier in the section. The check likely passes; the order of the loads stays the least-read part.

~~~text
tile_stack_cnx2_whispe_mpt1b.py: 40 modules, 1371 lines
Relative error of output 0 in the simulator: 2.859e-03
Relative error of output 1 in the simulator: 4.538e-03
Relative error of output 2 in the simulator: 5.964e-03
1 passed
~~~

## Why

The changed src/schedule.py called turn(4) before value(2) inside one tile_critical body, among whose instructions Tile inserts no waits (02-tile.md). In src/whispe/attend.py, turn adds the wait for PV of q-2 only if that mark already exists, so the ACT copy into PT0 was unordered against the PE read in value(2); RaceCondition named that pair. With the two calls swapped, the report did not return, and the run stopped at an uninitialized read of hAa in up of src/whispe/mlp_first.py, which had no PE wait for the marks of to_channels. With both marks passed to up, the check passed; the runs do not isolate hAb or bank b0.

For PT0, the copy for query 4 carried the PV 2 wait where value(2) was called earlier, as in the original and passing versions, and lacked it where value(2) came later.

Read before the verdict: src/schedule.py:1-80, src/schedule.py:81-160, src/common/order.py:1-59, src/whispe/attend.py:1-80, src/whispe/plan.py:1-27, src/whispe/mlp_first.py:1-43, src/common/transpose.py:1-39, src/common/softmax.py:1-11, docs/trainium-docs/programming-models/02-tile.md:114-175.
